# Will this change to a Trainium2 kernel pass its check?

The kernel runs 3 model parts in a row (whispd, granmoe, helium) on the 8 cores of one Trainium2 chip. It is written with Tile and Bass and kept as a source tree under src/, which a build step joins into one file. The check builds it, runs it in the instruction-level simulator with the race detector on, and compares the outputs with a reference. The source before the change passes.

## The change

~~~diff
--- a/src/common/exchange.py
+++ b/src/common/exchange.py
@@ -6,6 +6,8 @@
 class Exchange:
     def __init__(self, k, cc, dsts):
         self.k, self.cc, self.dsts = k, cc, dsts
+    def meet(self):
+        self.cc.wait_entry_barrier(synchronizes=self.dsts)
     def broadcast(self, name, src, hold=False, **pattern):
         [dst], sems = self.dsts, self.cc.sems
         inc = self.cc.remote_dma_broadcast_einops(dst, src, remote_sem=sems[ARRIVED], local_sem=sems[SENT], **pattern)
--- a/src/granmoe/loads.py
+++ b/src/granmoe/loads.py
@@ -1,4 +1,4 @@
-from src.common.stream import Gate, Load
+from src.common.stream import Gate, Load, pieces
 def loads(k, parts):
     names = {"g": "gate", "u": "up", "d": "down"}
     for part in parts.split():
@@ -6,7 +6,7 @@
             yield Gate(part[1:-1])
             continue
         src = k.ins[f"granmoe_w_{names[part[0]]}"][int(part[1]), :, :].rearrange("(k p) f -> p k f", p=128)
-        yield Load("w" + part, src)
+        yield from pieces("w" + part, src)
 def gates(k):
     yield Load("gates", k.ins["granmoe_gates"][:, :])
 
--- a/src/helium/plan.py
+++ b/src/helium/plan.py
@@ -6,15 +6,15 @@
     Buf("hwk", (128, DT, E), BF16, "g_in", "h_qkv"),
     Buf("hwv", (128, DT, E), BF16, "g_in", "h_qkv"),
     Buf("hwo", (128, DT, OUT), BF16, "g_in", "h_out"),
-    Buf("kpast", (PAST, B, E), BF16, "w_mix1", "g_mix"),
+    Buf("kpast", (PAST, B, E), BF16, "g_in", "g_mix"),
     Buf("vpast", (PAST, B, E), BF16, "g_in", "h_attn"),
     Buf("kT", (E, B, PAST), BF16, "g_mix", "h_attn"),
     Buf("trig", (2, 64), BF16, "w_in", "g_exp"),
-    Buf("trig2", (2, 128), BF16, "w_down", "w_down"),
-    Buf("trig_col", (128, 2), F32, "w_down", "w_down"),
-    Buf("swap", (128, 128), F32, "w_down", "w_down"),
-    Buf("turn", (128, 128), F32, "w_down", "h_qkv"),
-    Buf("ones_f", (128, 128), F32, "w_down", "h_attn"),
+    Buf("trig2", (2, 128), BF16, "w_sum", "w_sum"),
+    Buf("trig_col", (128, 2), F32, "w_sum", "w_sum"),
+    Buf("swap", (128, 128), F32, "w_sum", "w_sum"),
+    Buf("turn", (128, 128), F32, "w_sum", "h_qkv"),
+    Buf("ones_f", (128, 128), F32, "w_sum", "h_attn"),
     Buf("hx", (128, UNIQUE, B), BF16, "h_in", "h_out"),
     Buf("hxg", (128, DT, N), BF16, "h_in", "h_qkv"),
     Buf("hsq", (128, UNIQUE, B), BF16, "h_in", "h_in"),
--- a/src/schedule.py
+++ b/src/schedule.py
@@ -17,15 +17,13 @@
     return [*small, *plan.BUFS, *gplan.BUFS, *hplan.BUFS]
 def loads(k):
     yield from wloads.loads(k)
-    yield Gate("mix1")
-    yield from hloads.past(k, "k")
-    yield Gate("keys")
     yield from wloads.second(k)
     for group in hconfig.VECTORS:
         yield from vectors.loads(k, group)
     yield from gloads.gates(k)
     yield from hloads.trig(k)
-    yield from gloads.loads(k, "g0 u0 [mix2] d0 g1 u1 d1 [low] g2 u2 d2 g3 u3 d3")
+    yield from gloads.loads(k, "g0 u0 d0 g1 u1 d1 g2 u2 d2 g3 u3 d3")
+    yield from hloads.past(k, "k")
     yield from hloads.weights(k, "qkv")
     yield from hloads.past(k, "v")
     yield from hloads.weights(k, "o")
@@ -49,7 +47,6 @@
     for m in ("mix1", "mix2"):
         g.memset(k[m][64:, 1, :], 0.0)
     memory.twice(k)
-    enter.residual(k)
 def self_attention(k, bg):
     with opened(k, k["rx1"][:]) as x:
         late_setup(k)
@@ -59,58 +56,61 @@
         self_attn.run(k, bg)
         k.stage("w_mix1")
         x.gather("mix1", k["mix1"][:], "R p a t -> S p R a t")
-def cross_attention(k, bg):
-    keys, values = ([part(k, j) for j in range(2)] for part in (memory.key_parts, memory.value_parts))
-    with opened(k, *keys[1], *values[1], stream="pair", sends=2) as pair:
-        bg.step(4)
-        pair.to_pair(*keys, memory.ENGINES, 0)
+    enter.residual(k)
+def cross_attention(k, bg, pair, keys, values):
+    bg.step(4)
+    pair.to_pair(*keys, memory.ENGINES, 0)
+    k.vec.widen(wconfig.VECTORS[2], 6)
+    warm.run(k, 8, 6)
+    qkv.clear_queries(k, "cq")
+    k.nc.gpsimd.memset(k["pT2"][:, :, 96:], 0.0)
+    def fill():
+        bg.drain()
         pair.pair_sent("keys", keys[0], memory.ENGINES, 0)
-        k.vec.widen(wconfig.VECTORS[2], 6)
-        qkv.clear_queries(k, "cq")
-        def fill():
-            bg.drain()
-            pair.to_pair(*values, memory.ENGINES, 1)
-        k.stage("w_out1")
-        out_proj.run(k, "rx1", "woA", "woB", "xb1", "x_1", "h2", "h2T", "whispd_g_c", "whispd_b_c", fill)
+        pair.to_pair(*values, memory.ENGINES, 1)
+    k.stage("w_out1")
+    out_proj.run(k, "rx1", "woA", "woB", "xb1", "x_1", "h2", "h2T", "whispd_g_c", "whispd_b_c", fill)
     with opened(k, k["rx2"][:]) as x:
         k.stage("w_cq")
-        k.nc.gpsimd.memset(k["pT2"][:, :, 96:], 0.0)
         cross_attn.queries(k)
-        cross_attn.residual(k)
-        select.run(k)
         k.stage("w_cross")
         cross_attn.run(k)
         pair.pair_sent("values", values[0], memory.ENGINES, 1)
         k.stage("w_mix2")
         x.gather("mix2", k["mix2"][:], "R p a t -> S p R a t")
+    cross_attn.residual(k)
+    ffn.residual(k)
     warm.run(k, 14, 6)
 def feed_forward(k):
     with opened(k, k["rx3"][:]) as x:
         k.stage("w_out2")
-        out_proj.run(k, "rx2", "wcoA", "wcoB", "xb2", "x_2", "h3", "h3T", "whispd_g_m", "whispd_b_m", lambda: warm.run(k, 12, 6))
-        k.nc.scalar.preload_act_table(ACT.Gelu_apprx_tanh)
+        gelu = lambda: k.nc.scalar.preload_act_table(ACT.Gelu_apprx_tanh)
+        out_proj.run(k, "rx2", "wcoA", "wcoB", "xb2", "x_2", "h3", "h3T", "whispd_g_m", "whispd_b_m", lambda: warm.run(k, 12, 6), gelu)
         k.stage("w_up")
         ffn.up(k)
         k.nc.scalar.preload_act_table_set(norms.TABLES)
         k.stage("w_down")
-        k.vec.widen(hconfig.VECTORS[0], 0)
-        rope.make(k, 1)
         ffn.down(k)
         k.stage("w_sum")
         x.gather("low", k["part"][:LOW, :], "R p d -> S p R d")
     with opened(k, k["rx3b"][:], stream="side") as x:
         x.gather("high", k["part"][LOW:, :], "R p d -> S p R d")
-    warm.run(k, 18, 2)
+    select.run(k)
+    k.vec.widen(hconfig.VECTORS[0], 0)
+    rope.make(k, 1)
+    warm.run(k, 16, 2)
 def whispd(k):
     bg = Background(memory.units(k))
-    warm.run(k, 3, 7)
-    found = enter.stats(k)
-    k.stream.advance()
-    enter.run(k, *found)
-    bg.step(3)
-    k.vec.widen(wconfig.VECTORS[1], 4)
+    keys, values = ([part(k, j) for j in range(2)] for part in (memory.key_parts, memory.value_parts))
+    with opened(k, *keys[1], *values[1], stream="pair", sends=2) as pair:
+        warm.run(k, 3, 7)
+        found = enter.stats(k)
+        k.stream.advance()
+        enter.run(k, *found)
+        k.vec.widen(wconfig.VECTORS[1], 4)
+        pair.meet()
     self_attention(k, bg)
-    cross_attention(k, bg)
+    cross_attention(k, bg, pair, keys, values)
     feed_forward(k)
 def granmoe(k):
     with opened(k, k["rx5"][:]) as x:
--- a/src/whispd/ffn.py
+++ b/src/whispd/ffn.py
@@ -1,14 +1,16 @@
 from src.common.dt import ACT, ALU, F32
 from src.common.gemm import chain
-from src.whispd.config import HALF, KT
+from src.whispd.config import GROUPS, HALF, KT
+QUARTER = 1 / GROUPS
+def residual(k):
+    k.nc.gpsimd.tensor_scalar(k["bdown_row"][:], k["bdown_row"][:], QUARTER, None, ALU.mult)
 def up(k):
     nc = k.nc
     for m in range(KT):
         ps = k.banks.tile(m, (128, HALF), F32, "up_ps")
         chain(k, ps[:], ((k["wup"][:, c, m * 128:(m + 1) * 128], k["h3T"][:, c, :]) for c in range(KT)))
         nc.scalar.activation(k["hidT"][:, m, :], ps[:], ACT.Gelu_apprx_tanh, bias=k.vec.col("whispd_b_up", m))
-    nc.gpsimd.tensor_tensor(k["xb3"][:], k["x_2"][:], k["bdown_row"][:], ALU.add)
-    nc.gpsimd.tensor_scalar(k["xb3"][:], k["xb3"][:], 0.25, None, ALU.mult)
+    nc.vector.scalar_tensor_tensor(k["xb3"][:], k["x_2"][:], QUARTER, k["bdown_row"][:], ALU.mult, ALU.add)
 def down(k):
     for n in range(2):
         cols = slice(n * 384, (n + 1) * 384)
--- a/src/whispd/loads.py
+++ b/src/whispd/loads.py
@@ -17,13 +17,13 @@
     yield Load("x2", x[:2 * LOW, :].rearrange("(i t) d -> t i d", i=2), slice(0, LOW))
     yield Load("x2", x[2 * LOW:, :].rearrange("(i t) d -> t i d", i=2), slice(LOW, HALF))
     yield from vectors.loads(k, inward)
+    yield Load("wq", wide(w["q"]))
     yield Gate("x")
-    yield Load("mem0", mem[:, :3, :])
-    for n in "qk":
-        yield Load(f"w{n}", wide(w[n]))
+    yield Load("wk", wide(w["k"]))
     yield from vectors.loads(k, qk)
     yield Load("wv", wide(w["v"]))
     yield row(k, "v", 1)
+    yield Load("mem0", mem[:, :3, :])
     yield Load("wck", wide(w["ck"]))
     yield Load("mem1", mem[:, 3:, :])
     yield row(k, "o", HALF)
--- a/src/whispd/out_proj.py
+++ b/src/whispd/out_proj.py
@@ -5,7 +5,7 @@
 from src.common.gemm import chain
 from src.whispd.config import D, GROUPS, HALF, LN_EPS
 from src.whispd.enter import turn
-def run(k, rx, wA, wB, residual, x, h, hT, gain, bias, fill):
+def run(k, rx, wA, wB, residual, x, h, hT, gain, bias, fill, normed=lambda: None):
     mine = k[rx][:].rearrange("p (g h) a t -> p h g a t", h=2)[:, bass.ds(k.ids.pe % 2, 1), :, :, :]
     mine = mine.rearrange("p o g a t -> p (o g) a t")
     stats = k.small.tile([HALF, 2, 6], F32, name=f"st_{x}")
@@ -19,7 +19,8 @@
         chain(k, ps[:], pairs)
         k.nc.vector.tensor_tensor(k[x][:, cols], ps[:], k[residual][:, cols], ALU.add)
         norms.row_stats(k, k[x][:, cols], 1, stats, n)
+    norms.center(k, k[h][:], k[x][:], stats[:], mv[:], rstd[:], eps(k, LN_EPS, HALF))
+    normed()
     fill()
-    norms.center(k, k[h][:], k[x][:], stats[:], mv[:], rstd[:], eps(k, LN_EPS, HALF))
     turn(k, [k[h]], k[hT], gain, bias, (2, 3), HALF, "c")
 
--- a/src/whispd/plan.py
+++ b/src/whispd/plan.py
@@ -21,7 +21,7 @@
     Buf("woB", (64, 4, D), BF16, "w_in", "w_out1"),
     *[Buf(n, (HALF, D), BF16, "w_in", "w_up") for n in ("bo_row", "bco_row", "bdown_row")],
     Buf("xb1", (HALF, D), F32, "w_in", "w_out1"),
-    Buf("x_1", (HALF, D), F32, "w_out1", "w_cq"),
+    Buf("x_1", (HALF, D), F32, "w_out1", "w_mix2"),
     Buf("h2", (HALF, D), BF16, "w_out1", "w_out1"),
     Buf("h2T", (128, KT, HALF), BF16, "w_out1", "w_cq"),
     *[Buf(n, (128, KT, COLS), BF16, "w_in", {"wcq": "w_cq", "wck": "w_out1", "wcv": "w_cross"}[n]) for n in ("wcq", "wck", "wcv")],
@@ -40,7 +40,7 @@
     Buf("rx2", (128, 8, 2, HALF), BF16, "w_in", "w_out2"),
     Buf("wcoA", (128, 4, D), BF16, "w_in", "w_out2"),
     Buf("wcoB", (64, 4, D), BF16, "w_in", "w_out2"),
-    Buf("xb2", (HALF, D), F32, "w_cq", "w_out2"),
+    Buf("xb2", (HALF, D), F32, "w_mix2", "w_out2"),
     Buf("x_2", (HALF, D), F32, "w_out2", "w_up"),
     Buf("h3", (HALF, D), BF16, "w_out2", "w_out2"),
     Buf("h3T", (128, KT, HALF), BF16, "w_out2", "w_up"),
--- a/src/whispd/self_attn.py
+++ b/src/whispd/self_attn.py
@@ -27,7 +27,7 @@
     mx = k.small.tile([HALF, 3], F32, name="max1")
     for h in range(3):
         scores(k, h, mx)
-    bg.step()
+    bg.step(2)
     weights(k, 0)
     weights(k, 1)
     bg.step()
~~~

## Review

The change moves loads, buffer lifetimes, the pair exchange and several vector operations. What does src/schedule.py order in the old version, in its first 80 lines?

~~~text
$ cat -n src/schedule.py | sed -n '1,80p'
1	from concourse.mybir import EngineType
2	from src.common import consts, ids, norms, stream, vectors, warm
3	from src.common.background import Background
4	from src.common.dt import ACT
5	from src.common.exchange import opened
6	from src.common.stream import Gate
7	from src.granmoe import config as gconfig, enter as genter, experts, loads as gloads, plan as gplan, result as gresult, select
8	from src.helium import attn, config as hconfig, enter as henter, loads as hloads, out, past, plan as hplan, qkv as hqkv, rope
9	from src.whispd import config as wconfig, cross_attn, enter, ffn, loads as wloads, masks, memory, out_proj, plan, qkv, result, self_attn
10	from src.whispd.config import LOW
11	STAGES = ["w_in", "w_qkv", "w_self", "w_mix1", "w_out1", "w_cq", "w_cross", "w_mix2", "w_out2", "w_up", "w_down", "w_sum",
12	          "g_in", "g_exp", "g_mix", "h_in", "h_qkv", "h_attn", "h_mix", "h_out", "end"]
13	GROUPS = [*wconfig.VECTORS, *hconfig.VECTORS]
14	SHARDS = {**wconfig.SHARDS, **gconfig.SHARDS, **hconfig.SHARDS}
15	def bufs():
16	    small = [*consts.bufs("w_in", "end"), *ids.bufs("w_in", "end"), *vectors.bufs(GROUPS, "w_in", "h_in")]
17	    return [*small, *plan.BUFS, *gplan.BUFS, *hplan.BUFS]
18	def loads(k):
19	    yield from wloads.loads(k)
20	    yield Gate("mix1")
21	    yield from hloads.past(k, "k")
22	    yield Gate("keys")
23	    yield from wloads.second(k)
24	    for group in hconfig.VECTORS:
25	        yield from vectors.loads(k, group)
26	    yield from gloads.gates(k)
27	    yield from hloads.trig(k)
28	    yield from gloads.loads(k, "g0 u0 [mix2] d0 g1 u1 d1 [low] g2 u2 d2 g3 u3 d3")
29	    yield from hloads.weights(k, "qkv")
30	    yield from hloads.past(k, "v")
31	    yield from hloads.weights(k, "o")
32	def setup(k):
33	    k.ids = ids.Ids(k.nc)
34	    k.vec = vectors.Vectors(k, GROUPS)
35	    k.stream = stream.Stream(k, loads(k))
36	    k.stage("w_in")
37	    k.nc.scalar.preload_act_table_set(norms.TABLES)
38	    consts.make(k)
39	    ids.load(k)
40	    k.vec.widen(wconfig.VECTORS[0])
41	def late_setup(k):
42	    g = k.nc.gpsimd
43	    masks.run(k)
44	    qkv.clear_queries(k, "q")
45	    g.memset(k["kB"][64:, :], 0.0)
46	    qkv.set_ones(k, k["v1"])
47	    g.memset(k["pT1"][:, :, 96:], 0.0)
48	    qkv.set_ones(k, k["cv0"])
49	    for m in ("mix1", "mix2"):
50	        g.memset(k[m][64:, 1, :], 0.0)
51	    memory.twice(k)
52	    enter.residual(k)
53	def self_attention(k, bg):
54	    with opened(k, k["rx1"][:]) as x:
55	        late_setup(k)
56	        k.stage("w_qkv")
57	        qkv.run(k)
58	        k.stage("w_self")
59	        self_attn.run(k, bg)
60	        k.stage("w_mix1")
61	        x.gather("mix1", k["mix1"][:], "R p a t -> S p R a t")
62	def cross_attention(k, bg):
63	    keys, values = ([part(k, j) for j in range(2)] for part in (memory.key_parts, memory.value_parts))
64	    with opened(k, *keys[1], *values[1], stream="pair", sends=2) as pair:
65	        bg.step(4)
66	        pair.to_pair(*keys, memory.ENGINES, 0)
67	        pair.pair_sent("keys", keys[0], memory.ENGINES, 0)
68	        k.vec.widen(wconfig.VECTORS[2], 6)
69	        qkv.clear_queries(k, "cq")
70	        def fill():
71	            bg.drain()
72	            pair.to_pair(*values, memory.ENGINES, 1)
73	        k.stage("w_out1")
74	        out_proj.run(k, "rx1", "woA", "woB", "xb1", "x_1", "h2", "h2T", "whispd_g_c", "whispd_b_c", fill)
75	    with opened(k, k["rx2"][:]) as x:
76	        k.stage("w_cq")
77	        k.nc.gpsimd.memset(k["pT2"][:, :, 96:], 0.0)
78	        cross_attn.queries(k)
79	        cross_attn.residual(k)
80	        select.run(k)
~~~

What do the lines of schedule.py from 80 on hold of cross attention, the later phases and the main sequence?

~~~text
$ cat -n src/schedule.py | sed -n '80,159p'
80	        select.run(k)
81	        k.stage("w_cross")
82	        cross_attn.run(k)
83	        pair.pair_sent("values", values[0], memory.ENGINES, 1)
84	        k.stage("w_mix2")
85	        x.gather("mix2", k["mix2"][:], "R p a t -> S p R a t")
86	    warm.run(k, 14, 6)
87	def feed_forward(k):
88	    with opened(k, k["rx3"][:]) as x:
89	        k.stage("w_out2")
90	        out_proj.run(k, "rx2", "wcoA", "wcoB", "xb2", "x_2", "h3", "h3T", "whispd_g_m", "whispd_b_m", lambda: warm.run(k, 12, 6))
91	        k.nc.scalar.preload_act_table(ACT.Gelu_apprx_tanh)
92	        k.stage("w_up")
93	        ffn.up(k)
94	        k.nc.scalar.preload_act_table_set(norms.TABLES)
95	        k.stage("w_down")
96	        k.vec.widen(hconfig.VECTORS[0], 0)
97	        rope.make(k, 1)
98	        ffn.down(k)
99	        k.stage("w_sum")
100	        x.gather("low", k["part"][:LOW, :], "R p d -> S p R d")
101	    with opened(k, k["rx3b"][:], stream="side") as x:
102	        x.gather("high", k["part"][LOW:, :], "R p d -> S p R d")
103	    warm.run(k, 18, 2)
104	def whispd(k):
105	    bg = Background(memory.units(k))
106	    warm.run(k, 3, 7)
107	    found = enter.stats(k)
108	    k.stream.advance()
109	    enter.run(k, *found)
110	    bg.step(3)
111	    k.vec.widen(wconfig.VECTORS[1], 4)
112	    self_attention(k, bg)
113	    cross_attention(k, bg)
114	    feed_forward(k)
115	def granmoe(k):
116	    with opened(k, k["rx5"][:]) as x:
117	        k.stage("g_in")
118	        genter.run(k, (6, 7))
119	        k.stage("g_exp")
120	        experts.run(k, lambda: genter.token_norms(k, 4))
121	        k.stage("g_mix")
122	        gresult.tokens(k, hconfig.ROWS, 0)
123	        x.gather("tokens", k["y5"][:].rearrange("p c t -> p (c t)"), "R p n -> S p R n", hold=True)
124	    with opened(k, k["rx6"][:], stream="side") as x:
125	        x.scatter("parts", k["yb"][:], "R (S t) d -> S (R t) d")
126	    k.nc.scalar.preload_act_table_set(norms.TABLES)
127	    past.zeros(k)
128	    past.run(k)
129	    result.high(k, 1)
130	    result.rows(k, 2)
131	    genter.own_rows(k, 3)
132	def helium(k):
133	    with opened(k, k["rx7"][:], stream="side") as x:
134	        k.stage("h_in")
135	        henter.run(k)
136	        henter.token_norms(k)
137	        k.stage("h_qkv")
138	        hqkv.run(k)
139	        gresult.rows(k, 6)
140	        x.gather("rows", k["y16"][:], "R t d -> S (R t) d")
141	    with opened(k, k["rx8"][:]) as x:
142	        k.stage("h_attn")
143	        attn.run(k)
144	        k.stage("h_mix")
145	        x.gather("heads", k["hmix"][:], "R p n -> S p R n")
146	    gresult.store(k)
147	    henter.natural(k)
148	    warm.run(k, 10, 1)
149	    with opened(k, k["rx9"][:]) as x:
150	        k.stage("h_out")
151	        out.run(k)
152	        x.gather("out", k["hy"][:], "R b c -> S b R c")
153	    out.store(k)
154	def run(k):
155	    with k.tc.manual_schedule(engines={EngineType.PE, EngineType.Activation, EngineType.DVE, EngineType.Pool}):
156	        setup(k)
157	        whispd(k)
158	        granmoe(k)
159	        helium(k)
~~~

The change extends src/common/exchange.py by a meet method. Who increments and who waits on the semaphores there?

~~~text
$ cat -n src/common/exchange.py | sed -n '1,38p'
1	from contextlib import contextmanager
2	from concourse import bass, mybir
3	from concourse.replica_groups import get_hbm_peer
4	from src.common.dt import GROUP
5	ARRIVED, SENT = range(2)
6	class Exchange:
7	    def __init__(self, k, cc, dsts):
8	        self.k, self.cc, self.dsts = k, cc, dsts
9	    def broadcast(self, name, src, hold=False, **pattern):
10	        [dst], sems = self.dsts, self.cc.sems
11	        inc = self.cc.remote_dma_broadcast_einops(dst, src, remote_sem=sems[ARRIVED], local_sem=sems[SENT], **pattern)
12	        own = self.k.nc.gpsimd.remote_dma_broadcast_local_sem_inc
13	        self.k.marks[name] = self.cc.wait_inc(sems[SENT], own, acquire_for_writing=[src], block_collective=True)
14	        self.cc.wait_inc(sems[ARRIVED], inc, acquire=[dst], block_collective=hold)
15	    def gather(self, name, src, pattern, hold=False):
16	        self.broadcast(name, src, hold, repeat=pattern)
17	    def scatter(self, name, src, pattern, hold=False):
18	        self.broadcast(name, src, hold, rearrange=pattern)
19	    def to_pair(self, srcs, dsts, engines, turn):
20	        sems = self.cc.sems[2 * turn:2 * turn + 2]
21	        for arm in self.k.tc.SwitchCoreId([mybir.EngineType.Pool], n=128):
22	            peer = get_hbm_peer(arm.pa)
23	            self.cc.remote_dma_fused([
24	                bass.RemoteDMATransfer(
25	                    dma_engine_mask=mask & peer.peer_dma_mask,
26	                    srcs=[src],
27	                    dsts=[bass.Dst(dst, rid=peer.peer_routing_id, pnc=peer.peer_pid, write_sem=sems[ARRIVED].sem)],
28	                )
29	                for dst, src, mask in zip(dsts, srcs, engines, strict=True)
30	            ], local_sem=sems[SENT])
31	        self.cc.wait_inc(sems[ARRIVED], sum(e.bit_count() for e in engines), acquire=dsts)
32	    def pair_sent(self, name, srcs, engines, turn):
33	        n = sum(e.bit_count() for e in engines)
34	        self.k.marks[name] = self.cc.wait_inc(self.cc.sems[2 * turn + SENT], n, acquire_for_writing=srcs, block_collective=True)
35	@contextmanager
36	def opened(k, *dsts, stream=None, sends=1):
37	    with k.tc.collective(replica_groups=GROUP, shared_outs=list(dsts), sems=2 * sends, stream=stream) as cc:
38	        yield Exchange(k, cc, list(dsts))
~~~

Exchange lacks meet in the old version. Which windows do the whispd buffers carry?

~~~text
$ cat -n src/whispd/plan.py | sed -n '1,57p'
1	from src.common.arena import Buf
2	from src.common.dt import BF16, F32
3	from src.whispd.config import COLS, D, E, HALF, HEADS, KT, LOW, S
4	BUFS = [
5	    Buf("x2", (HALF, 2, D), BF16, "w_in", "w_mix1"),
6	    Buf("h1", (HALF, 2, D), BF16, "w_in", "w_qkv"),
7	    Buf("h1T", (128, KT, 2 * HALF), BF16, "w_in", "w_qkv"),
8	    *[Buf(n, (128, KT, COLS), BF16, "w_in", "w_qkv") for n in ("wq", "wk", "wv")],
9	    Buf("bv_row", (1, COLS), BF16, "w_in", "w_qkv"),
10	    *[Buf(f"q{h}", (128, HALF), BF16, "w_in", "w_self") for h in range(3)],
11	    Buf("kA", (128, 2 * HALF), BF16, "w_qkv", "w_self"),
12	    Buf("kB", (128, 2 * HALF), BF16, "w_in", "w_self"),
13	    Buf("v1", (HALF, 2, HEADS, E + 1), BF16, "w_in", "w_self"),
14	    *[Buf(n, (HALF, 2, HALF), BF16, "w_in", "w_self") for n in ("mask", "maskT")],
15	    Buf("diag1", (HALF, 3, HALF), BF16, "w_self", "w_self"),
16	    Buf("pT1", (HALF, 6, 128), BF16, "w_in", "w_self"),
17	    Buf("mixn1", (HALF, COLS), BF16, "w_self", "w_self"),
18	    Buf("mix1", (128, 2, HALF), BF16, "w_in", "w_mix1"),
19	    Buf("rx1", (128, 8, 2, HALF), BF16, "w_in", "w_out1"),
20	    Buf("woA", (128, 4, D), BF16, "w_in", "w_out1"),
21	    Buf("woB", (64, 4, D), BF16, "w_in", "w_out1"),
22	    *[Buf(n, (HALF, D), BF16, "w_in", "w_up") for n in ("bo_row", "bco_row", "bdown_row")],
23	    Buf("xb1", (HALF, D), F32, "w_in", "w_out1"),
24	    Buf("x_1", (HALF, D), F32, "w_out1", "w_cq"),
25	    Buf("h2", (HALF, D), BF16, "w_out1", "w_out1"),
26	    Buf("h2T", (128, KT, HALF), BF16, "w_out1", "w_cq"),
27	    *[Buf(n, (128, KT, COLS), BF16, "w_in", {"wcq": "w_cq", "wck": "w_out1", "wcv": "w_cross"}[n]) for n in ("wcq", "wck", "wcv")],
28	    Buf("bcv_row", (1, COLS), BF16, "w_in", "w_cross"),
29	    *[Buf(f"mem{i}", (128, 3, D), BF16, "w_in", "w_mix1") for i in range(2)],
30	    Buf("memT", (128, KT, S // 2), BF16, "w_in", "w_cross"),
31	    Buf("wck2", (128, KT, 128), BF16, "w_in", "w_out1"),
32	    Buf("bck2", (128, 1), F32, "w_in", "w_out1"),
33	    *[Buf(f"{n}{i}", (128, S // 2), BF16, "w_in", "w_cross") for n in ("ckA", "ckB") for i in range(2)],
34	    *[Buf(f"cv{i}", (128, 6, HEADS, E + 1), BF16, "w_in", "w_cross") for i in range(2)],
35	    *[Buf(f"cq{h}", (128, HALF), BF16, "w_in", "w_cross") for h in range(3)],
36	    Buf("diag2", (HALF, 3, HALF), BF16, "w_cross", "w_cross"),
37	    Buf("pT2", (128, 36, 128), BF16, "w_mix1", "w_cross"),
38	    Buf("mixn2", (HALF, COLS), BF16, "w_cross", "w_cross"),
39	    Buf("mix2", (128, 2, HALF), BF16, "w_in", "w_mix2"),
40	    Buf("rx2", (128, 8, 2, HALF), BF16, "w_in", "w_out2"),
41	    Buf("wcoA", (128, 4, D), BF16, "w_in", "w_out2"),
42	    Buf("wcoB", (64, 4, D), BF16, "w_in", "w_out2"),
43	    Buf("xb2", (HALF, D), F32, "w_cq", "w_out2"),
44	    Buf("x_2", (HALF, D), F32, "w_out2", "w_up"),
45	    Buf("h3", (HALF, D), BF16, "w_out2", "w_out2"),
46	    Buf("h3T", (128, KT, HALF), BF16, "w_out2", "w_up"),
47	    Buf("xb3", (HALF, D), F32, "w_up", "w_down"),
48	    Buf("wup", (128, KT, D), BF16, "w_in", "w_up"),
49	    Buf("wdown", (128, KT, D), BF16, "w_in", "w_down"),
50	    Buf("hidT", (128, KT, HALF), BF16, "w_up", "w_down"),
51	    Buf("part", (HALF, D), BF16, "w_in", "w_sum"),
52	    Buf("y0Tb", (128, KT, 64), BF16, "g_mix", "g_mix"),
53	    Buf("y0", (128, D), BF16, "g_mix", "g_mix"),
54	    Buf("y0b", (64, D), BF16, "g_mix", "g_mix"),
55	    Buf("rx3", (LOW, 8, D), BF16, "w_mix2", "g_in"),
56	    Buf("rx3b", (HALF - LOW, 8, D), BF16, "w_mix2", "g_mix"),
57	]
~~~

schedule.py lines 51 and 105 to 111 take memory.twice and memory.units, and the change removes bg.step(3) after enter.run. What do memory.py's units, key_parts, value_parts and twice touch?

~~~text
$ cat -n src/whispd/memory.py | sed -n '1,50p'
1	from src.common import transpose
2	from src.common.dt import ACT, BF16, F32
3	from src.common.gemm import chain
4	from src.whispd.config import COLS, E, KT
5	from src.whispd.qkv import make_values
6	TILES = 6
7	RING = (4, 5, 6, 7)
8	def turn(k, i, bank):
9	    t = k.banks.tile(bank, (128, KT, 128), BF16, "memT_ps")
10	    transpose.blocks(k, t, k[f"mem{i // 3}"][:, i % 3, :], range(KT), 128)
11	    out = k["memT"][:, :, i * 128:(i + 1) * 128]
12	    (k.nc.scalar.copy if i < 4 else k.nc.vector.tensor_copy)(out, t[:])
13	def keys(k, n, part, bank):
14	    cols = slice(n * 384, (n + 1) * 384)
15	    ps = k.banks.tile(bank, (128, 384), F32, "ck_ps")
16	    if part == 0:
17	        chain(k, ps[:], ((k["wck"][:, c, 0:128], k["memT"][:, c, cols]) for c in range(KT)))
18	        k.nc.scalar.activation(k["ckA0"][:, cols], ps[:], ACT.Identity, bias=k.vec.col("whispd_b_ck"))
19	    else:
20	        chain(k, ps[:], ((k["wck2"][:, c, :], k["memT"][:, c, cols]) for c in range(KT)))
21	        k.nc.scalar.activation(k["ckB0"][:, cols], ps[:], ACT.Identity, bias=k["bck2"][:])
22	def twice(k):
23	    for j in range(2):
24	        k.nc.gpsimd.tensor_copy(k["wck2"][:, :, 64 * j:64 * j + 64], k["wck"][:, :, 128:COLS])
25	    k.nc.gpsimd.tensor_copy(k["bck2"][0:64, :], k.vec.col("whispd_b_ck", 1, 64))
26	    k.nc.gpsimd.tensor_copy(k["bck2"][64:128, :], k.vec.col("whispd_b_ck", 1, 64))
27	def values(k, i, bank):
28	    ps = k.banks.tile(bank, (128, COLS), F32, "cv_ps")
29	    make_values(k, ps[:], [k["memT"][:, c, i * 128:(i + 1) * 128] for c in range(KT)], k["wcv"], k["bcv_row"])
30	    k.nc.scalar.copy(k["cv0"][:, i, :, :E], ps[:].rearrange("p (h e) -> p h e", e=E))
31	def units(k):
32	    ring = 0
33	    for n in range(2):
34	        for i in range(3 * n, 3 * n + 3):
35	            turn(k, i, RING[ring % 4])
36	            ring += 1
37	            yield
38	        for part in range(2):
39	            keys(k, n, part, RING[ring % 4])
40	            ring += 1
41	            yield
42	    for i in range(TILES):
43	        values(k, i, RING[ring % 4])
44	        ring += 1
45	        yield
46	ENGINES = (0x00FF, 0xFF00)
47	def key_parts(k, j):
48	    return [k[f"ck{n}{j}"][:] for n in "AB"]
49	def value_parts(k, j):
50	    return [k[f"cv{j}"][:, s, :, :] for s in (slice(0, 3), slice(3, 6))]
~~~

schedule.py lines 53 to 61 run self attention with bg inside a collective; the change raises one bg.step there to 2. Where in self_attn.py do the background units run?

~~~text
$ cat -n src/whispd/self_attn.py | sed -n '1,40p'
1	from src.common import softmax, warm
2	from src.common.dt import F32
3	from src.whispd.config import HALF, SCALE
4	from src.whispd.mix import divide, turn
5	from src.whispd.qkv import V
6	def keys(k, h):
7	    return k["kB" if h == 2 else "kA"]
8	def scores(k, h, mx):
9	    ps = k.banks.tile(h, (HALF, 2 * HALF), F32, "s1_ps")
10	    k.nc.tensor.matmul(ps[:], k["ident"][:HALF, :HALF], k["mask"][:].rearrange("p i t -> p (i t)"), start=True, stop=False)
11	    k.nc.tensor.matmul(ps[:], k[f"q{h}"][:], keys(k, h)[:], start=False, stop=True)
12	    softmax.row_max(k, mx[:, h:h + 1], ps[:])
13	    softmax.neg_diag(k, k["diag1"][:, h, :], mx[:, h:h + 1], HALF)
14	def weights(k, h):
15	    st = k.banks.tile(h, (HALF, 2, HALF), F32, "st1_ps")
16	    k.nc.tensor.matmul(st[:], k["ident"][:HALF, :HALF], k["maskT"][:], start=True, stop=False)
17	    softmax.shift(k, st[:], k["diag1"][:, h:h + 1, :].to_broadcast([HALF, 2, HALF]), HALF, start=False)
18	    for i in range(2):
19	        k.nc.tensor.matmul(st[:, i, :], keys(k, h)[:, i * HALF:(i + 1) * HALF], k[f"q{h}"][:], start=False, stop=i == 1)
20	    softmax.exp(k, k["pT1"][:, 2 * h:2 * h + 2, :HALF], st[:], SCALE)
21	def mix(k, h, bank):
22	    pv = k.banks.tile(bank, (128, V), F32, "pv1_ps")
23	    for i in range(2):
24	        k.nc.tensor.matmul(pv[:], k["pT1"][:, 2 * h + i, :], k["v1"][:, i, h, :], start=i == 0, stop=i == 1)
25	    divide(k, k["mixn1"], pv, h)
26	def run(k, bg):
27	    mx = k.small.tile([HALF, 3], F32, name="max1")
28	    for h in range(3):
29	        scores(k, h, mx)
30	    bg.step()
31	    weights(k, 0)
32	    weights(k, 1)
33	    bg.step()
34	    mix(k, 0, 3)
35	    weights(k, 2)
36	    mix(k, 1, 0)
37	    bg.step()
38	    mix(k, 2, 1)
39	    warm.run(k, 2, 4)
40	    turn(k, k["mix1"], k["mixn1"], (3, 2))
~~~

What does background.py contain?

~~~text
$ grep -rnE . src/common/background.py
1:class Background:
2:    def __init__(self, units):
3:        self.units = iter(units)
4:    def step(self, count=1):
5:        for _ in range(count):
6:            next(self.units, None)
7:    def drain(self):
8:        for _ in self.units:
9:            pass
~~~

Background.step advances one unit per count. Old steps before to_pair of the keys: 3 (schedule 110) plus 3 (self_attn 30, 33, 37) plus 4 (schedule 65), equal 10; new: 2+1+1+4, equal 8, while the second keys pair is units 9 and 10. Does any other line in src/ step?

~~~text
$ grep -rnE 'bg\b|\.step\(|\.drain\(|Background|ck[AB]|\bmemory\.' src
src/schedule.py:3:from src.common.background import Background
src/schedule.py:51:    memory.twice(k)
src/schedule.py:53:def self_attention(k, bg):
src/schedule.py:59:        self_attn.run(k, bg)
src/schedule.py:62:def cross_attention(k, bg):
src/schedule.py:63:    keys, values = ([part(k, j) for j in range(2)] for part in (memory.key_parts, memory.value_parts))
src/schedule.py:65:        bg.step(4)
src/schedule.py:66:        pair.to_pair(*keys, memory.ENGINES, 0)
src/schedule.py:67:        pair.pair_sent("keys", keys[0], memory.ENGINES, 0)
src/schedule.py:71:            bg.drain()
src/schedule.py:72:            pair.to_pair(*values, memory.ENGINES, 1)
src/schedule.py:83:        pair.pair_sent("values", values[0], memory.ENGINES, 1)
src/schedule.py:105:    bg = Background(memory.units(k))
src/schedule.py:110:    bg.step(3)
src/schedule.py:112:    self_attention(k, bg)
src/schedule.py:113:    cross_attention(k, bg)
src/common/background.py:1:class Background:
src/whispd/plan.py:33:    *[Buf(f"{n}{i}", (128, S // 2), BF16, "w_in", "w_cross") for n in ("ckA", "ckB") for i in range(2)],
src/whispd/memory.py:18:        k.nc.scalar.activation(k["ckA0"][:, cols], ps[:], ACT.Identity, bias=k.vec.col("whispd_b_ck"))
src/whispd/memory.py:21:        k.nc.scalar.activation(k["ckB0"][:, cols], ps[:], ACT.Identity, bias=k["bck2"][:])
src/whispd/self_attn.py:26:def run(k, bg):
src/whispd/self_attn.py:30:    bg.step()
src/whispd/self_attn.py:33:    bg.step()
src/whispd/self_attn.py:37:    bg.step()
~~~

The step grep listed every bg.step: schedule 65 and 110, self_attn 30, 33, 37; after the change eight units precede the key send and memory.py's second keys pair falls to the drain. exchange.py line 23 calls cc.remote_dma_fused and the change adds cc.wait_entry_barrier. Where does the library define them, wait_inc and the collective context?

~~~text
$ grep -rnE 'def (remote_dma_fused|wait_entry_barrier|wait_inc|collective|remote_dma_broadcast_einops|_entry_barrier|tile_critical)\b|class .*[Cc]ollective' lib/concourse
(library or docs, not printed)
~~~

The library grep pointed to tile.py 603 for the collective context class. What does it state about reads of a sent source after the send?

~~~text
$ cat -n lib/concourse/tile.py | sed -n '603,682p'
(library or docs, not printed)
~~~

By tile.py 632 to 641 Tile does not track the completion of a send with local_sem, so it does not hold an ACT write of ckA0 traced before the wait_inc until the send has read its source. How does the simulator treat a DMA that reads SBUF never written?

~~~text
$ grep -rnE '[Uu]ninit|never written|unwritten|not been written' lib/concourse
(library or docs, not printed)
~~~

The uninitialised grep pointed to bass_interp_rust.pyi 453 to 465, a check on by default that raises for unwritten bytes. Does that text cover DMA sources, and how are unwritten reads reported in the same file region?

~~~text
$ cat -n lib/concourse/bass_interp_rust.pyi | sed -n '435,500p'
(library or docs, not printed)
~~~

Those lines of bass_interp_rust.pyi describe a check that by default raises on reads of unwritten bytes. The step grep does decide the main hazard: eight units precede to_pair for the keys, and units nine and ten write the second halves. Is the failure reported as a bad read?

## Verdict

1. The change removes bg.step(3) (schedule 110) and turns self_attn 30 into step(2); self_attn 33 and 37 and schedule 65 remain. The step grep over src/ showed no other steps.
2. Units in memory.py 31 to 41 are three turns, two keys, three turns, two keys: ten before the values. Old steps before to_pair were 3+1+1+1+4 = 10. New steps are 2+1+1+4 = 8.
3. Units 9 and 10, keys(1, 0) and keys(1, 1), write columns 384 to 768 of ckA0 and ckB0 (memory.py 14 to 21). They now run in fill's bg.drain(), after to_pair has sent the whole tiles (key_parts, memory.py 47).
4. ckA0 and ckB0 open at w_in (plan 33), the first stage, so the send finds those columns unwritten. The check described at bass_interp_rust.pyi 461 to 465 by default raises on unwritten bytes; that it covers this DMA source is likely, not read.
5. pair_sent("keys") now follows the drain, and by tile.py 636 to 639 Tile does not track the completion of a local_sem send, so it does not order the late ACT writes behind that completion: a data race is the second possible report. The send follows the mix1 gather, the writes come in fill, called inside out_proj.run after norms.center and before its turn, so the unwritten read likely comes first.
6. Load order and SBUF packing stay open, weighed lower.

Forecast: bad read.

## The check

~~~text
tile_stack_whispd_granmoe_helium.py: 47 modules, 1317 lines
E   concourse.bass_interp.WorkerFailure: Worker process crashed during simulation: 1 (exit code 1), 4 (exit code 1), 5 (exit code 1), 7 (exit code 1)
E   Worker 1 raised RuntimeError: Attempt to read data for sbuf tensor ckA0_144 (id: 15) accessed memory that's partially uninitialized [len(self.mem_ids) = 180]
E   caused by RuntimeError: in instruction I-598: OpDebugInfo(OpDebugInfoData { op_name: None, tensorizer_id: None, filename: Some("tile_stack_whispd_granmoe_helium.py"), lineno: Some(122), bass_funcname: Some("common_exchange__Exchange.to_pair"), kernel_name: Some("test_tile_stack_whispd_granmoe_helium:timed_kernel"), 
E   (The other workers' errors are in this exception's `raised`, and on stderr.)
1 failed
~~~

## Finding the cause

The output answered yes: core 0's to_pair read partly unwritten ckA0 at instruction I-598. The forecast's unit counts leave two keys units behind the send. What are the exact lines of the changed cross_attention, and what stands around its step?

~~~text
$ cat -n src/schedule.py | sed -n '40,116p'
40	    g = k.nc.gpsimd
41	    masks.run(k)
42	    qkv.clear_queries(k, "q")
43	    g.memset(k["kB"][64:, :], 0.0)
44	    qkv.set_ones(k, k["v1"])
45	    g.memset(k["pT1"][:, :, 96:], 0.0)
46	    qkv.set_ones(k, k["cv0"])
47	    for m in ("mix1", "mix2"):
48	        g.memset(k[m][64:, 1, :], 0.0)
49	    memory.twice(k)
50	def self_attention(k, bg):
51	    with opened(k, k["rx1"][:]) as x:
52	        late_setup(k)
53	        k.stage("w_qkv")
54	        qkv.run(k)
55	        k.stage("w_self")
56	        self_attn.run(k, bg)
57	        k.stage("w_mix1")
58	        x.gather("mix1", k["mix1"][:], "R p a t -> S p R a t")
59	    enter.residual(k)
60	def cross_attention(k, bg, pair, keys, values):
61	    bg.step(4)
62	    pair.to_pair(*keys, memory.ENGINES, 0)
63	    k.vec.widen(wconfig.VECTORS[2], 6)
64	    warm.run(k, 8, 6)
65	    qkv.clear_queries(k, "cq")
66	    k.nc.gpsimd.memset(k["pT2"][:, :, 96:], 0.0)
67	    def fill():
68	        bg.drain()
69	        pair.pair_sent("keys", keys[0], memory.ENGINES, 0)
70	        pair.to_pair(*values, memory.ENGINES, 1)
71	    k.stage("w_out1")
72	    out_proj.run(k, "rx1", "woA", "woB", "xb1", "x_1", "h2", "h2T", "whispd_g_c", "whispd_b_c", fill)
73	    with opened(k, k["rx2"][:]) as x:
74	        k.stage("w_cq")
75	        cross_attn.queries(k)
76	        k.stage("w_cross")
77	        cross_attn.run(k)
78	        pair.pair_sent("values", values[0], memory.ENGINES, 1)
79	        k.stage("w_mix2")
80	        x.gather("mix2", k["mix2"][:], "R p a t -> S p R a t")
81	    cross_attn.residual(k)
82	    ffn.residual(k)
83	    warm.run(k, 14, 6)
84	def feed_forward(k):
85	    with opened(k, k["rx3"][:]) as x:
86	        k.stage("w_out2")
87	        gelu = lambda: k.nc.scalar.preload_act_table(ACT.Gelu_apprx_tanh)
88	        out_proj.run(k, "rx2", "wcoA", "wcoB", "xb2", "x_2", "h3", "h3T", "whispd_g_m", "whispd_b_m", lambda: warm.run(k, 12, 6), gelu)
89	        k.stage("w_up")
90	        ffn.up(k)
91	        k.nc.scalar.preload_act_table_set(norms.TABLES)
92	        k.stage("w_down")
93	        ffn.down(k)
94	        k.stage("w_sum")
95	        x.gather("low", k["part"][:LOW, :], "R p d -> S p R d")
96	    with opened(k, k["rx3b"][:], stream="side") as x:
97	        x.gather("high", k["part"][LOW:, :], "R p d -> S p R d")
98	    select.run(k)
99	    k.vec.widen(hconfig.VECTORS[0], 0)
100	    rope.make(k, 1)
101	    warm.run(k, 16, 2)
102	def whispd(k):
103	    bg = Background(memory.units(k))
104	    keys, values = ([part(k, j) for j in range(2)] for part in (memory.key_parts, memory.value_parts))
105	    with opened(k, *keys[1], *values[1], stream="pair", sends=2) as pair:
106	        warm.run(k, 3, 7)
107	        found = enter.stats(k)
108	        k.stream.advance()
109	        enter.run(k, *found)
110	        k.vec.widen(wconfig.VECTORS[1], 4)
111	        pair.meet()
112	    self_attention(k, bg)
113	    cross_attention(k, bg, pair, keys, values)
114	    feed_forward(k)
115	def granmoe(k):
116	    with opened(k, k["rx5"][:]) as x:
~~~

Which steps does the changed source take before to_pair, across all of src/?

~~~text
$ grep -rnE '\.step\(|\.drain\(|to_pair|pair_sent|\.meet' src
src/schedule.py:61:    bg.step(4)
src/schedule.py:62:    pair.to_pair(*keys, memory.ENGINES, 0)
src/schedule.py:68:        bg.drain()
src/schedule.py:69:        pair.pair_sent("keys", keys[0], memory.ENGINES, 0)
src/schedule.py:70:        pair.to_pair(*values, memory.ENGINES, 1)
src/schedule.py:78:        pair.pair_sent("values", values[0], memory.ENGINES, 1)
src/schedule.py:111:        pair.meet()
src/common/exchange.py:21:    def to_pair(self, srcs, dsts, engines, turn):
src/common/exchange.py:34:    def pair_sent(self, name, srcs, engines, turn):
src/whispd/self_attn.py:30:    bg.step(2)
src/whispd/self_attn.py:33:    bg.step()
src/whispd/self_attn.py:37:    bg.step()
~~~

Does check.log name any tile or instruction other than ckA0 and to_pair among the crashed workers' errors?

~~~text
$ grep -rnE 'RuntimeError|Attempt to read|RaceCondition|SemaphoreRace' check.log
17:RuntimeError: in instruction I-598: OpDebugInfo(OpDebugInfoData { op_name: None, tensorizer_id: None, filename: Some("tile_stack_whispd_granmoe_helium.py"), lineno: Some(122), bass_funcname: Some("common_exchange__Exchange.to_pair"), kernel_name: Some("test_tile_stack_whispd_granmo
33:RuntimeError: Attempt to read data for sbuf tensor ckA0_144 (id: 15) accessed memory that's partially uninitialized [len(self.mem_ids) = 180]
35:RuntimeError: in instruction I-601: OpDebugInfo(OpDebugInfoData { op_name: None, tensorizer_id: None, filename: Some("tile_stack_whispd_granmoe_helium.py"), lineno: Some(122), bass_funcname: Some("common_exchange__Exchange.to_pair"), kernel_name: Some("test_tile_stack_whispd_granmo
51:RuntimeError: Attempt to read data for sbuf tensor ckA0_144 (id: 15) accessed memory that's partially uninitialized [len(self.mem_ids) = 180]
53:RuntimeError: in instruction I-596: OpDebugInfo(OpDebugInfoData { op_name: None, tensorizer_id: None, filename: Some("tile_stack_whispd_granmoe_helium.py"), lineno: Some(122), bass_funcname: Some("common_exchange__Exchange.to_pair"), kernel_name: Some("test_tile_stack_whispd_granmo
69:RuntimeError: Attempt to read data for sbuf tensor ckA0_144 (id: 15) accessed memory that's partially uninitialized [len(self.mem_ids) = 180]
71:RuntimeError: in instruction I-594: OpDebugInfo(OpDebugInfoData { op_name: None, tensorizer_id: None, filename: Some("tile_stack_whispd_granmoe_helium.py"), lineno: Some(122), bass_funcname: Some("common_exchange__Exchange.to_pair"), kernel_name: Some("test_tile_stack_whispd_granmo
87:RuntimeError: Attempt to read data for sbuf tensor ckA0_144 (id: 15) accessed memory that's partially uninitialized [len(self.mem_ids) = 180]
102:E   Worker 1 raised RuntimeError: Attempt to read data for sbuf tensor ckA0_144 (id: 15) accessed memory that's partially uninitialized [len(self.mem_ids) = 180]
103:E   caused by RuntimeError: in instruction I-598: OpDebugInfo(OpDebugInfoData { op_name: None, tensorizer_id: None, filename: Some("tile_stack_whispd_granmoe_helium.py"), lineno: Some(122), bass_funcname: Some("common_exchange__Exchange.to_pair"), kernel_name: Some("test_tile_stac
~~~

Which PSUM banks do out_proj and the warm helper take, since two more keys units would run ahead of warm.run(k, 8, 6)?

~~~text
$ grep -rnE 'banks.tile|banks\[|warm.run|RING' src
src/schedule.py:64:    warm.run(k, 8, 6)
src/schedule.py:83:    warm.run(k, 14, 6)
src/schedule.py:88:        out_proj.run(k, "rx2", "wcoA", "wcoB", "xb2", "x_2", "h3", "h3T", "whispd_g_m", "whispd_b_m", lambda: warm.run(k, 12, 6), gelu)
src/schedule.py:101:    warm.run(k, 16, 2)
src/schedule.py:106:        warm.run(k, 3, 7)
src/schedule.py:148:    warm.run(k, 10, 1)
src/common/warm.py:3:    ps = k.banks.tile(bank, (128, 512), F32, "warm_ps")
src/common/stream.py:3:RING = 24
src/common/stream.py:18:        self.sems = [k.tc.alloc_semaphore(f"load{i}") for i in range(RING)]
src/common/stream.py:36:        k, sem = self.k, self.sems[self.count % RING]
src/common/vectors.py:56:        t = self.k.banks.tile(bank, (P, group.columns), BF16, "vec_t")
src/whispd/cross_attn.py:10:        ps = k.banks.tile(j, (rows, HALF), F32, "cq_ps")
src/whispd/cross_attn.py:20:        self.pv = k.banks.tile(7, (128, 3, V), F32, "pv2_ps")
src/whispd/cross_attn.py:23:        s = k.banks.tile(2 * (self.scored % 2), (HALF, 2, 512), F32, "s2_ps")
src/whispd/cross_attn.py:35:        st = k.banks.tile(4 + n, (128, 4, HALF), F32, "st2_ps")
src/whispd/mix.py:10:        t = k.banks.tile(banks[j], (hi - lo, HALF), BF16, "mixT_ps")
src/whispd/result.py:8:    ps = k.banks.tile(bank, (128, KT, 2, 32), F32, "xTb_ps")
src/whispd/result.py:15:        t = k.banks.tile(bank, (n, KT, 128), BF16, "y0_ps")
src/whispd/enter.py:9:        t = k.banks.tile(banks[j], (128, 3, rows * len(h)), BF16, "hT_ps")
src/whispd/memory.py:7:RING = (4, 5, 6, 7)
src/whispd/memory.py:9:    t = k.banks.tile(bank, (128, KT, 128), BF16, "memT_ps")
src/whispd/memory.py:15:    ps = k.banks.tile(bank, (128, 384), F32, "ck_ps")
src/whispd/memory.py:28:    ps = k.banks.tile(bank, (128, COLS), F32, "cv_ps")
src/whispd/memory.py:35:            turn(k, i, RING[ring % 4])
src/whispd/memory.py:39:            keys(k, n, part, RING[ring % 4])
src/whispd/memory.py:43:        values(k, i, RING[ring % 4])
src/whispd/self_attn.py:9:    ps = k.banks.tile(h, (HALF, 2 * HALF), F32, "s1_ps")
src/whispd/self_attn.py:15:    st = k.banks.tile(h, (HALF, 2, HALF), F32, "st1_ps")
src/whispd/self_attn.py:22:    pv = k.banks.tile(bank, (128, V), F32, "pv1_ps")
src/whispd/self_attn.py:39:    warm.run(k, 2, 4)
src/whispd/ffn.py:10:        ps = k.banks.tile(m, (128, HALF), F32, "up_ps")
src/whispd/ffn.py:17:        ps = k.banks.tile(6 + n, (HALF, 384), F32, "down_ps")
src/whispd/out_proj.py:16:        ps = k.banks.tile(n, (HALF, 384), F32, "o_ps")
src/whispd/qkv.py:24:    a = k.banks.tile(0, (128, 3 * HALF), F32, "qkA_ps")
src/whispd/qkv.py:25:    b = k.banks.tile(1, (64, 3 * HALF), F32, "qkB_ps")
src/whispd/qkv.py:32:    v = k.banks.tile(2, (HALF, 2, COLS), F32, "v_ps")
src/granmoe/experts.py:5:    g = k.banks.tile(2 * i, (T, F), F32, "gate_ps")
src/granmoe/experts.py:6:    u = k.banks.tile(2 * i + 1, (T, F), F32, "up_ps")
src/granmoe/experts.py:16:    t = k.banks.tile(4 + i, (128, FT, T), BF16, "hidT_ps")
src/granmoe/experts.py:26:    y = [k.banks.tile(6 + n, (T, 512), F32, "y_ps") for n in range(2)]
(60 lines in all)
~~~

The grep showed schedule.py 61 and self_attn.py 30, 33, 37 as the complete list of steps, and the workers' errors in check.log as ckA0 in to_pair. The four keys units take banks 7, 4, 4 and 5 from memory.py's ring, out_proj.py 16 banks 0 and 1. Does a count of six at schedule.py 61 let the check pass?

The message names ckA0, partly uninitialised, read by Exchange.to_pair. memory.units yields ten units before the values: three turns, two keys for columns 0 to 384, three turns, two keys for columns 384 to 768 (memory.py 31 to 41). The change removed bg.step(3) from whispd and raised only self_attn.py 30 to step(2), so self_attn.py 30, 33 and 37 take 2+1+1 = 4 units and schedule.py 61 four more, 8 in place of 10. The units left over, keys(1, 0) and keys(1, 1), write the second halves of ckA0 and ckB0 in fill's bg.drain() at schedule.py 68, after to_pair at line 62 has sent both tiles whole. Six units at line 61 restore the ten.

~~~diff
--- a/src/schedule.py
+++ b/src/schedule.py
@@ -58,7 +58,7 @@
         x.gather("mix1", k["mix1"][:], "R p a t -> S p R a t")
     enter.residual(k)
 def cross_attention(k, bg, pair, keys, values):
-    bg.step(4)
+    bg.step(6)
     pair.to_pair(*keys, memory.ENGINES, 0)
     k.vec.widen(wconfig.VECTORS[2], 6)
     warm.run(k, 8, 6)
~~~

The two keys units will be traced ahead of to_pair, so the sent ckA0 and ckB0 will be written in full and the drain will hold the six values units alone. The check will likely pass; slot reuse of the pair collective is the remaining doubt.

~~~text
tile_stack_whispd_granmoe_helium.py: 47 modules, 1317 lines
Relative error of output 0 in the simulator: 4.667e-03
Relative error of output 1 in the simulator: 4.865e-03
Relative error of output 2 in the simulator: 5.770e-03
1 passed
~~~

## Why

memory.units in src/whispd/memory.py yields ten units ahead of the values units; the ninth and tenth write columns 384 to 768 of ckA0 and ckB0. The change removed bg.step(3) from whispd and raised one bg.step in self_attn.py to 2, so 2+1+1 units there and four in cross_attention made eight before pair.to_pair for the keys, which takes both tiles whole. The last two keys units fell to bg.drain() in fill, traced after that send. The check stopped in Exchange.to_pair on partially uninitialized ckA0; the printed messages do not name ckB0. With bg.step(4) changed to bg.step(6) in cross_attention, and nothing else, the check passed.

Here the key send held where ten background units were traced before it, in the source before the change and in the version that passed, and failed where eight were.

Read before the verdict: src/schedule.py:1-80, src/schedule.py:80-159, src/common/exchange.py:1-38, src/whispd/plan.py:1-57, src/whispd/memory.py:1-50, src/whispd/self_attn.py:1-40, lib/concourse/tile.py:603-682, lib/concourse/bass_interp_rust.pyi:435-500.
